# Will this change to a Trainium2 kernel pass its check?

The kernel runs 3 model parts in a row (bertb, ebf, cerebras) on the 8 cores of one Trainium2 chip. It is written with Tile and Bass and kept as a source tree under src/, which a build step joins into one file. The check builds it, runs it in the instruction-level simulator with the race detector on, and compares the outputs with a reference. The source before the change passes.

## The change

~~~diff
--- a/src/bertb/attend.py
+++ b/src/bertb/attend.py
@@ -1,6 +1,7 @@
 from src.bertb import project
-from src.bertb.config import SEG0, T
+from src.bertb.config import LOC, SEG0, T
 from src.bertb.project import windows
+from src.common import exchange
 from src.common.types import ACT, ALU, AX
 CHUNKS = (("a", 0, 256), ("a", 256, 512), ("a", 768, 512), ("b", 256, 480), ("b", 0, 256))
 N_KEY = T // 128
@@ -30,9 +31,9 @@
     nc, att = k.nc, k.s.att
     m, g = units(c)[u][1], unit0(c) + u
     nc.vector.wait_ge(att["mx"], 2 * g + 2)
-    if g >= 4:
-        nc.vector.wait_ge(att["rw"], g - 3)
-    nc.vector.tensor_reduce(k.t["nm"][0:m, g % 4 : g % 4 + 1], k.t["pm"][0:m, 2 * g % 8 : 2 * g % 8 + 2], AX.X, ALU.max, negate=True).then_inc(att["nm"], 1)
+    if g >= 8:
+        nc.vector.wait_ge(att["rw"], g - 7)
+    nc.vector.tensor_reduce(k.t["nm"][0:m, g % 8 : g % 8 + 1], k.t["pm"][0:m, 2 * g % 8 : 2 * g % 8 + 2], AX.X, ALU.max, negate=True).then_inc(att["nm"], 1)
 def turn(k, c, u):
     nc, att = k.nc, k.s.att
     m, g = units(c)[u][1], unit0(c) + u
@@ -40,7 +41,7 @@
     if u == 0 and c >= 2:
         nc.tensor.wait_ge(att["mv"], c - 1)
     row = k.arena.bank(mix_bank(c), 1, m, 128 * u, row0=64)
-    nc.tensor.matmul(row, k.t["nm"][0:m, g % 4 : g % 4 + 1], k.t["ident"][0:m, 0:m], start=True, stop=True).then_inc(att["rw"], 1)
+    nc.tensor.matmul(row, k.t["nm"][0:m, g % 8 : g % 8 + 1], k.t["ident"][0:m, 0:m], start=True, stop=True).then_inc(att["rw"], 1)
 def row_copy(k, c):
     head, q0, nq = CHUNKS[c]
     k.nc.scalar.wait_ge(k.s.att["rw"], unit0(c + 1))
@@ -101,11 +102,16 @@
             by = lambda ap: ap.rearrange("p (g r q) -> p g r q", g=3, r=8)
         op = nc.vector.tensor_tensor(out, by(num), by(t["kept"][:, half, 0:nq]), ALU.mult)
     op.then_inc(att["mv"], 1)
+HALVES = [(c, u, half) for c in range(len(CHUNKS)) for u in range(len(units(c))) for half in range(2)]
+EARLY = 8
+def step(j):
+    return (j - EARLY) * 27 // 20 if j < 28 else 2 * j - 28
 def ahead(c, i):
-    u = len(units(c))
-    if i < 8:
-        return [(score, c, j // 2, j % 2) for j in range(2 * u) if 8 * j // (2 * u) == i]
-    return [(turn, c, j) for j in range(u) if (j == u - 1) == (i == 9)]
+    out = [(score, *HALVES[j]) for j in range(EARLY, len(HALVES)) if step(j) == N_KEY * c + i]
+    if i >= 8 and c + 1 < len(CHUNKS):
+        u = len(units(c + 1))
+        out += [(turn, c + 1, j) for j in range(u) if (j == u - 1) == (i == 9)]
+    return out
 def run(k, item):
     item[0](k, *item[1:])
     if item[0] is score and item[3] == 1:
@@ -119,14 +125,15 @@
     nc.scalar.wait_ge(s.pe, n.pe)
     nc.vector.wait_ge(s.pe, n.pe)
     nc.vector.memset(k.t["mixa"][:, T:], 0.0)
-    for u in range(2):
-        run(k, (score, 0, u, 0))
-        run(k, (score, 0, u, 1))
-        project.values(k, n, u)
+    for c in range(3):
+        for half in HALVES[2 * c : 2 * c + 2]:
+            run(k, (score, *half))
+        project.values(k, n, c)
     turn(k, 0, 0)
     turn(k, 0, 1)
     row_copy(k, 0)
-    project.values(k, n, 2)
+    for half in HALVES[6:EARLY]:
+        run(k, (score, *half))
     nc.tensor.wait_ge(s.act, n.act + 3)
     n = n._replace(pe=n.pe + 3, act=n.act + 3)
     for c in range(len(CHUNKS)):
@@ -137,7 +144,7 @@
             if i == 1 and c:
                 inverse(k, n, c - 1)
                 mix(k, n, c - 1)
-            for item in ahead(c + 1, i) if c + 1 < len(CHUNKS) else ():
+            for item in ahead(c, i):
                 run(k, item)
             product(k, c, i)
             if i + 2 < N_KEY:
@@ -147,7 +154,7 @@
     inverse(k, n, c)
     mix(k, n, c)
     return n._replace(act=n.act + 2 * len(CHUNKS), dve=n.dve + 4)
-def windows_of_a(k, n):
+def send_a(k, n):
     nc, s, t = k.nc, k.s, k.t
     nc.gpsimd.wait_ge(s.att["mv"], 3)
     nc.gpsimd.wait_ge(s.pool, n.pool)
@@ -155,5 +162,13 @@
     nc.gpsimd.tensor_copy(send[:, :, 0:64], t["mixa"][:, 0:SEG0].rearrange("p (r q) -> p r q", r=8)).then_inc(s.pool, 1)
     segs = windows(t["mixa"], SEG0 - 4, 40).rearrange("p (g r) q -> p g r q", g=3)
     nc.gpsimd.tensor_copy(send[:, :, 64:].rearrange("p r (g q) -> p g r q", g=3), segs).then_inc(s.pool, 1)
+    nc.gpsimd.wait_ge(s.pool, n.pool + 2)
+    scatter(k, slice(0, 64), "mix0a")
     return n._replace(pool=n.pool + 2)
+def send_b(k):
+    k.nc.gpsimd.wait_ge(k.s.att["mv"], len(CHUNKS))
+    scatter(k, slice(64, 128), "mix0b")
+def scatter(k, rows, sem):
+    t = k.t
+    exchange.scatter(k, t["recv"][rows, :, 0:LOC], t["send"][rows].rearrange("p r q -> p (r q)"), sem, "R p (S f) -> S p R f")
 
--- a/src/bertb/config.py
+++ b/src/bertb/config.py
@@ -10,6 +10,7 @@
 SEG0 = 512
 LOC = 64 + SEGS * WIN
 TILES = ((0, 64), (64, 120))
+WIDE = 64 + 128
 HALF = LOC // 2
 EPS = 1e-5
 
--- a/src/bertb/ffn.py
+++ b/src/bertb/ffn.py
@@ -1,11 +1,16 @@
-from src.bertb.config import D, EPS, LOC, TILES
+from src.bertb.config import D, EPS, LOC, TILES, WIDE
 from src.bertb.plan import B_DOWN, B_O
 from src.common import norm, stream, transpose
 from src.common.types import ACT, ALU
 from src.common.vec import column
 ORDER = (1, 0)
+COLS = {0: slice(0, 64), 1: slice(64, WIDE)}
 def pair(k, bank, m):
     return k.arena.bank(bank, m, 1024).rearrange("p (b x) -> p b x", b=2)[:, :, 0:384]
+def pads(k, n):
+    for name in ("recv", "x1T", "hidT"):
+        k.nc.gpsimd.memset(k.t[name][:, :, LOC:], 0.0).then_inc(k.s.pool, 1)
+    return n._replace(pool=n.pool + 3)
 def halves(ap):
     return ap.rearrange("p (b x) -> p b x", b=2)
 def project(k, n):
@@ -15,20 +20,22 @@
     nc.tensor.wait_ge(s.first["rows0"], 32)
     nc.tensor.wait_ge(s.att["mx"], 2 * 16)
     for i in ORDER:
-        m = TILES[i][1]
+        m = (64, 128)[i]
         for b in range(2):
             ps = pair(k, 2 * i, m)[:, b]
-            nc.tensor.matmul(ps, t["ident"][0:m, 0:m], t["own"][0:m, i, 384 * b : 384 * b + 384], start=True, stop=False)
+            nc.tensor.matmul(ps, t["ident"][0 : TILES[i][1], 0:m], t["own"][0 : TILES[i][1], i, 384 * b : 384 * b + 384], start=True, stop=False)
             nc.tensor.matmul(ps, t["ones"][0:1, 0:m], t["rows0"][0:1, B_O + 384 * b : B_O + 384 * b + 384], start=False, stop=False)
     for w in wo:
         stream.arrived(nc.tensor, s, w)
-    nc.tensor.wait_ge(s.rx["mix0"], 16)
+    nc.tensor.wait_ge(s.rx["mix0a"], 16)
+    nc.tensor.wait_ge(s.rx["mix0b"], 16)
+    nc.tensor.wait_ge(s.pool, n.pool)
     for i in ORDER:
-        first, m = TILES[i]
+        m = (64, 128)[i]
         for r in range(8):
             for b in range(2):
                 op = nc.tensor.matmul(
-                    pair(k, 2 * i, m)[:, b], t["recv"][:, r, first : first + m], wo[r % 2].tensor[:, r // 2, 384 * b : 384 * b + 384], start=False, stop=r == 7
+                    pair(k, 2 * i, m)[:, b], t["recv"][:, r, COLS[i]], wo[r % 2].tensor[:, r // 2, 384 * b : 384 * b + 384], start=False, stop=r == 7
                 )
         op.then_inc(s.pe, 1)
     return n._replace(pe=n.pe + 2)
@@ -66,21 +73,21 @@
             nc.tensor.wait_ge(s.act, n.act + h - 3)
         ps = k.arena.bank(h % 4, 128, LOC)
         for c in range(6):
-            op = nc.tensor.matmul(ps, w.tensor[:, c, 128 * (h % 6) : 128 * (h % 6) + 128], t["x1T"][:, c, :], start=c == 0, stop=c == 5)
+            op = nc.tensor.matmul(ps, w.tensor[:, c, 128 * (h % 6) : 128 * (h % 6) + 128], t["x1T"][:, c, 0:LOC], start=c == 0, stop=c == 5)
         op.then_inc(s.pe, 1)
         nc.scalar.wait_ge(s.pe, n.pe + h + 1)
         bias = t["vec"][:, column("bertb_b_up") + h : column("bertb_b_up") + h + 1]
-        nc.scalar.activation(out=t["hidT"][:, h, :], in_=ps, func=ACT.Gelu_apprx_tanh, bias=bias).then_inc(s.act, 1)
+        nc.scalar.activation(out=t["hidT"][:, h, 0:LOC], in_=ps, func=ACT.Gelu_apprx_tanh, bias=bias).then_inc(s.act, 1)
     return n._replace(pe=n.pe + 24, act=n.act + 24)
 def down(k, n):
     nc, s, t = k.nc, k.s, k.t
     for i in ORDER:
-        first, m = TILES[i]
+        m = (64, 128)[i]
         for b in range(2):
             ps = pair(k, 4 + 2 * i, m)[:, b]
             nc.tensor.matmul(ps, t["ones"][0:1, 0:m], t["rows0"][0:1, B_DOWN + 384 * b : B_DOWN + 384 * b + 384], start=True, stop=False)
             for c in range(3):
-                x1 = t["x1T"][:, 3 * b + c, first : first + m]
+                x1 = t["x1T"][:, 3 * b + c, COLS[i]]
                 nc.tensor.matmul(ps[:, 128 * c : 128 * c + 128], x1, t["ident"][:], start=False, stop=False)
     for h in range(24):
         w = k.u[f"bertb_down{h // 6}"]
@@ -88,10 +95,10 @@
             stream.arrived(nc.tensor, s, w)
         nc.tensor.wait_ge(s.act, n.act + h + 1)
         for i in ORDER:
-            first, m = TILES[i]
+            m = (64, 128)[i]
             for b in range(2):
                 op = nc.tensor.matmul(
-                    pair(k, 4 + 2 * i, m)[:, b], t["hidT"][:, h, first : first + m], w.tensor[:, h % 6, 384 * b : 384 * b + 384], start=False, stop=h == 23
+                    pair(k, 4 + 2 * i, m)[:, b], t["hidT"][:, h, COLS[i]], w.tensor[:, h % 6, 384 * b : 384 * b + 384], start=False, stop=h == 23
                 )
             if h == 23 or (h % 6 == 5 and i == ORDER[1]):
                 op.then_inc(s.pe, 1)
--- a/src/bertb/plan.py
+++ b/src/bertb/plan.py
@@ -1,5 +1,5 @@
 from concourse import bass
-from src.bertb.config import D, HALF, LOC, T
+from src.bertb.config import D, HALF, LOC, T, WIDE
 from src.common import arena as A
 from src.common.stream import Unit, by_chunks
 from src.common.types import BF16, F32
@@ -15,8 +15,8 @@
         ("qbn", [64, PAD], BF16, 50016),
         ("qb", [128, 8 * HALF], BF16, 52608),
         ("vab", [128, 10, 2, 128], BF16, 54080),
-        ("recv", [128, 8, LOC], BF16, 59200),
-        ("rows0", [1, 2112], BF16, 62144),
+        ("recv", [128, 8, WIDE], BF16, 59200),
+        ("rows0", [1, 2112], BF16, 62272),
         ("own", [120, 2, D], BF16, 67136),
         ("gm_bm", [120, 2, D], BF16, 70208),
         ("pm", [128, 8], F32, 73280),
@@ -32,9 +32,9 @@
     ]
     ffn = [
         ("zhat", [120, 2, D], BF16, 15360),
-        ("x1T", [128, 6, LOC], BF16, 18432),
-        ("hidT", [128, 24, LOC], BF16, 20640),
-        ("tmp", [120, 2, D], F32, 29472),
+        ("x1T", [128, 6, WIDE], BF16, 18432),
+        ("hidT", [128, 24, WIDE], BF16, 20736),
+        ("tmp", [120, 2, D], F32, 29952),
     ]
     return A.table(arena, A.WORK, A.END, first + over_xs + ffn)
 PE_PROJECT, PE_VEC, PE_ATTEND, PE_OUT, PE_NORM, PE_UP, PE_DOWN, PE_END = 0, 16, 19, 22, 24, 28, 52, 57
--- a/src/cerebras/plan.py
+++ b/src/cerebras/plan.py
@@ -24,7 +24,7 @@
             ("qb_raw", [128, T], BF16, 12448),
             ("qb2", [128, 128], BF16, 12960),
             ("vc", [128, 2, T], BF16, 13216),
-            ("mask", [128, 3, T], BF16, 28320),
+            ("mask", [128, 3, T], BF16, 28448),
             ("prob2", [128, 3, T], BF16, 14240),
             ("prob2T", [128, 3, 2, 128], BF16, 15776),
             ("mix_own", [128, 384], BF16, 17312),
--- a/src/common/consts.py
+++ b/src/common/consts.py
@@ -6,7 +6,7 @@
         arena, A.CONST, A.DIAG,
         [
             ("ident", [128, 128], BF16, 0),
-            ("flip", [128, 120], BF16, 256),
+            ("flip", [128, 128], BF16, 256),
             ("ones", [128, 512], BF16, 512),
             ("vec", [128, 384], F32, 1536),
             ("vec_rows", [128, 3, 128], BF16, 3072),
@@ -26,7 +26,7 @@
     nc.gpsimd.memset(t["ident"][:], 0.0).then_inc(s.pool, 1)
     nc.gpsimd.memset(t["flip"][:], 0.0).then_inc(s.pool, 1)
     nc.gpsimd.wait_ge(s.pool, n.pool + 2)
-    for name, base, step, width in (("ident", 0, -1, 128), ("flip", -119, 1, 120)):
+    for name, base, step, width in (("ident", 0, -1, 128), ("flip", -119, 1, 128)):
         nc.gpsimd.affine_select(
             out=t[name][:], in_=t[name][:], compare_op=ALU.not_equal, fill=1.0, base=base, pattern=[[step, width]], channel_multiplier=1
         ).then_inc(s.pool, 1)
--- a/src/common/sems.py
+++ b/src/common/sems.py
@@ -13,7 +13,7 @@
     sent: object
     done: object
 ATT = ("sc", "mx", "nm", "rw", "rc", "st", "ex", "av", "mv")
-RX = ("mix0", "key0", "key1", "val0", "val1", "hand", "seg2", "mix2a", "mix2b", "row2a", "row2b", "sum2a", "sum2b", "out0", "out1", "out2a", "out2b")
+RX = ("mix0a", "mix0b", "key0", "key1", "val0", "val1", "hand", "seg2", "mix2a", "mix2b", "row2a", "row2b", "sum2a", "sum2b", "out0", "out1", "out2a", "out2b")
 FIRST = ("pid", "wk", "wq", "wv", "x0", "x1", "x2", "x3", "x4", "vec", "row", "rows0", "xpad", "own", "bcast", "pbpad", "row1", "row2", "vec2", "xs2", "ebf_bias0", "ebf_bias1")
 def alloc(tc):
     new = tc.alloc_semaphore
--- a/src/ebf/attend.py
+++ b/src/ebf/attend.py
@@ -13,7 +13,7 @@
         stream.arrived(nc.tensor, s, bias)
     if h >= 2:
         nc.tensor.wait_ge(att["ex"], ATT["ex"] + h - 1)
-    ps = k.arena.bank(2 * (h % 2), LOC, 768)
+    ps = k.arena.bank(2 * (h % 2), 128, 768)
     for g in range(3):
         window = bias.tensor[:, h % 6, 256 * g : 256 * g + 256].rearrange("p (r a i) -> p a r i", r=8, a=2)
         op = accumulate(nc, ps[:, 256 * g : 256 * g + 256], [(t["flip"][0:LOC, :], window)], start=g != 1, stop=False)
@@ -26,7 +26,7 @@
         op = accumulate(nc, ps[:, 256 * g : 256 * g + 256], [(rows_of(t["qT"], h)[:, h // 2, :], keys)], start=False, stop=g != 0)
     op.then_inc(att["sc"], 1)
     nc.vector.wait_ge(att["sc"], ATT["sc"] + h + 1)
-    nc.vector.tensor_reduce(t["max_sum"][:, h : h + 1], ps, AX.X, ALU.max, negate=True).then_inc(att["nm"], 1)
+    nc.vector.tensor_reduce(t["max_sum"][:, h : h + 1], ps[0:LOC], AX.X, ALU.max, negate=True).then_inc(att["nm"], 1)
 def exponential(k, n, h):
     nc, att, t = k.nc, k.s.att, k.t
     nc.scalar.wait_ge(att["nm"], ATT["nm"] + h + 1)
--- a/src/ebf/hand.py
+++ b/src/ebf/hand.py
@@ -4,7 +4,7 @@
 def emit(k, n):
     nc, s, t = k.nc, k.s, k.t
     m, x = 32, t["y1"][0:32, :]
-    nc.gpsimd.wait_ge(s.tx, 80)
+    nc.gpsimd.wait_ge(s.tx, 96)
     nc.gpsimd.wait_ge(s.dve, n.dve)
     nc.gpsimd.wait_ge(s.act, n.act)
     exchange.gather(k, k.dram["y1_all"][:, :], x, "seg2", "R p f -> S (R p) f")
--- a/src/ebf/merge.py
+++ b/src/ebf/merge.py
@@ -43,22 +43,23 @@
     nc.tensor.wait_ge(s.dve, n.dve)
     nc.tensor.wait_ge(s.act, n.act)
     for b in range(2):
-        ps = pair(k.arena, 4, OWN)[:, b]
+        ps = pair(k.arena, 4, 128)[:, b]
         part = slice(384 * b, 384 * b + 384)
         accumulate(nc, ps, [(t["sel"][:], t["y0"][0:LOC, 1, part])], stop=False)
-        accumulate(nc, ps, [(t["ones"][0:1, 0:OWN], t["rows1"][0:1, B_MERGE + 384 * b : B_MERGE + 384 * b + 384])], start=False, stop=False)
+        accumulate(nc, ps, [(t["ones"][0:1, 0:128], t["rows1"][0:1, B_MERGE + 384 * b : B_MERGE + 384 * b + 384])], start=False, stop=False)
     for g in range(3):
         for c in range(4 * g, 4 * g + 4):
             x = t["pairT"][:, c, :].rearrange("p (g q) -> p g q", g=3)
             op = accumulate(nc, k.arena.bank(g, 128, OWN, OWN * (c % 4)), [(t["dg3"][:, c, j, :], x[:, :, j : j + 32]) for j in range(3)])
         op.then_inc(s.pe, 1)
-        out = t["mT"][:, 4 * g : 4 * g + 4, :].rearrange("p c q -> p (c q)")
+        out = t["mT"][:, 4 * g : 4 * g + 4, 0:OWN]
         if g % 2:
             nc.scalar.wait_ge(s.pe, n.pe + g + 1)
-            nc.scalar.copy(out, k.arena.bank(g, 128, 4 * OWN)).then_inc(s.act, 1)
+            nc.scalar.copy(out, k.arena.bank(g, 128, 4 * OWN).rearrange("p (c q) -> p c q", c=4)).then_inc(s.act, 1)
         else:
             nc.vector.wait_ge(s.pe, n.pe + g + 1)
-            nc.vector.tensor_copy(out, k.arena.bank(g, 128, 4 * OWN)).then_inc(s.dve, 1)
+            nc.vector.tensor_copy(out, k.arena.bank(g, 128, 4 * OWN).rearrange("p (c q) -> p c q", c=4)).then_inc(s.dve, 1)
+    nc.tensor.wait_ge(s.pool, n.pool)
     for i in range(2):
         stream.arrived(nc.tensor, s, k.u[f"ebf_merge{i}"])
     for c in range(12):
@@ -66,7 +67,7 @@
             nc.tensor.wait_ge(s.act if c == 4 else s.dve, n.act + 1 if c == 4 else n.dve + 1 + c // 8)
         w = k.u[f"ebf_merge{c // 6}"].tensor[:, c % 6]
         for b in range(2):
-            op = accumulate(nc, pair(k.arena, 4, OWN)[:, b], [(t["mT"][:, c, :], w[:, 384 * b : 384 * b + 384])], start=False, stop=c == 11)
+            op = accumulate(nc, pair(k.arena, 4, 128)[:, b], [(t["mT"][:, c, :], w[:, 384 * b : 384 * b + 384])], start=False, stop=c == 11)
     op.then_inc(s.pe, 1)
     return n._replace(pe=n.pe + 4, dve=n.dve + 2, act=n.act + 1)
 
--- a/src/ebf/mlp.py
+++ b/src/ebf/mlp.py
@@ -35,22 +35,22 @@
         ps = k.arena.bank(h % 4, 128, OWN)
         accumulate(nc, ps, [(w.tensor[:, c, 128 * (h % 6) : 128 * (h % 6) + 128], t["h2T"][:, c, :]) for c in range(6)]).then_inc(s.pe, 1)
         nc.scalar.wait_ge(s.pe, n.pe + h + 1)
-        nc.scalar.activation(out=t["hid1T"][:, h, :], in_=ps, func=ACT.Silu, bias=bias[h]).then_inc(s.act, 1)
+        nc.scalar.activation(out=t["hid1T"][:, h, 0:OWN], in_=ps, func=ACT.Silu, bias=bias[h]).then_inc(s.act, 1)
     return n._replace(pe=n.pe + 12, act=n.act + 12)
 def down(k, n):
     nc, s, t = k.nc, k.s, k.t
     for b in range(2):
-        ps = pair(k.arena, 6, OWN)[:, b]
+        ps = pair(k.arena, 6, 128)[:, b]
         part = slice(384 * b, 384 * b + 384)
-        accumulate(nc, ps, [(t["ident"][0:OWN, 0:OWN], t["x2"][:, part])], stop=False)
-        accumulate(nc, ps, [(t["ones"][0:1, 0:OWN], t["rows1"][0:1, B_DOWN + 384 * b : B_DOWN + 384 * b + 384])], start=False, stop=False)
+        accumulate(nc, ps, [(t["ident"][0:OWN, :], t["x2"][:, part])], stop=False)
+        accumulate(nc, ps, [(t["ones"][0:1, 0:128], t["rows1"][0:1, B_DOWN + 384 * b : B_DOWN + 384 * b + 384])], start=False, stop=False)
     for h in range(12):
         w = k.u[f"ebf_down{h // 6}"]
         if h % 6 == 0:
             stream.arrived(nc.tensor, s, w)
         nc.tensor.wait_ge(s.act, n.act + h + 1)
         for b in range(2):
-            op = accumulate(nc, pair(k.arena, 6, OWN)[:, b], [(t["hid1T"][:, h, :], w.tensor[:, h % 6, 384 * b : 384 * b + 384])], start=False, stop=h == 11)
+            op = accumulate(nc, pair(k.arena, 6, 128)[:, b], [(t["hid1T"][:, h, :], w.tensor[:, h % 6, 384 * b : 384 * b + 384])], start=False, stop=h == 11)
     op.then_inc(s.pe, 1)
     n = n._replace(pe=n.pe + 12, act=n.act + 12)
     nc.vector.wait_ge(s.pe, n.pe + 1)
--- a/src/ebf/plan.py
+++ b/src/ebf/plan.py
@@ -36,7 +36,7 @@
             ("diag_g", [LOC, LOC], F32, 27840),
             ("gated", [128, 12, MID], BF16, 22112),
             ("pairT", [128, 12, MID], BF16, 24576),
-            ("mT", [128, 12, OWN], BF16, 15392),
+            ("mT", [128, 12, 128], BF16, 15392),
             ("ones_f", [128, 128], F32, 27328),
             ("prob", [128, 2, D], BF16, 29344),
             ("probT", [128, 2, 6, 128], BF16, 32416),
@@ -47,16 +47,16 @@
             ("hgT", [128, 6, LOC], BF16, 57056),
             ("key_own", [128, 6, OWN], BF16, 58496),
             ("value_own", [OWN, D], BF16, 59648),
-            ("qT", [128, 6, LOC], BF16, 61184),
+            ("qT", [128, 6, 128], BF16, 61184),
             ("x2", [OWN, D], BF16, 65792),
             ("xhat2", [OWN, D], BF16, 67328),
             ("h2T", [128, 6, OWN], BF16, 68864),
-            ("hid1T", [128, 12, OWN], BF16, 70016),
+            ("hid1T", [128, 12, 128], BF16, 18464),
             ("y1", [OWN, D], BF16, 61184),
             ("hand_all", [128, 8, 6, 32], BF16, 62720),
-            ("max_sum", [LOC, 24], F32, 27232),
-            ("sel", [LOC, OWN], BF16, 27040),
-            ("ha_own", [128, 6, OWN], BF16, 68864),
+            ("max_sum", [LOC, 24], F32, 28320),
+            ("sel", [LOC, 128], BF16, 27040),
+            ("ha_own", [128, 6, 128], BF16, 68672),
             ("xhat3", [32, D], BF16, 54080),
             ("hand_own", [128, 6, 32], BF16, 58496),
         ],
--- a/src/ebf/project.py
+++ b/src/ebf/project.py
@@ -29,12 +29,13 @@
     w = k.u["ebf_v"]
     stream.arrived(nc.tensor, s, w)
     nc.tensor.wait_ge(s.first["row1"], 48)
-    nc.vector.tensor_copy(t["ha_own"][:].rearrange("p c (g q) -> p c g q", g=3), t["haT"][:].rearrange("p c (g q) -> p c g q", g=3)[:, :, :, 4:36]).then_inc(s.dve, 1)
+    nc.vector.tensor_copy(t["ha_own"][:, :, 0:OWN].rearrange("p c (g q) -> p c g q", g=3), t["haT"][:].rearrange("p c (g q) -> p c g q", g=3)[:, :, :, 4:36]).then_inc(s.dve, 1)
     nc.tensor.wait_ge(s.dve, n.dve + 1)
+    nc.tensor.wait_ge(s.pool, n.pool)
     for b in range(2):
-        ps = pair(k.arena, 6, OWN)[:, b]
+        ps = pair(k.arena, 6, 128)[:, b]
         part = slice(384 * b, 384 * b + 384)
-        accumulate(nc, ps, [(t["ones"][0:1, 0:OWN], t["rows1"][0:1, B_V + 384 * b : B_V + 384 * b + 384])], stop=False)
+        accumulate(nc, ps, [(t["ones"][0:1, 0:128], t["rows1"][0:1, B_V + 384 * b : B_V + 384 * b + 384])], stop=False)
         accumulate(nc, ps, [(t["ha_own"][:, c, :], w.tensor[:, c, part]) for c in range(6)], start=False).then_inc(s.pe, 1)
     nc.vector.wait_ge(s.pe, n.pe + 1)
     nc.vector.tensor_copy(t["value_own"][:, 0:384], pair(k.arena, 6, OWN)[:, 0]).then_inc(s.dve, 1)
@@ -43,7 +44,7 @@
     return n._replace(pe=n.pe + 2, dve=n.dve + 2, act=n.act + 1)
 def send(k, n):
     nc, s, t = k.nc, k.s, k.t
-    nc.gpsimd.wait_ge(s.tx, 16)
+    nc.gpsimd.wait_ge(s.tx, 32)
     for i in range(2):
         nc.gpsimd.wait_ge(s.dve, n.dve - 3 + i)
         nc.gpsimd.wait_ge(s.act, n.act - 3 + 2 * i)
@@ -66,6 +67,6 @@
         ps = k.arena.bank(6 + m % 2, 128, LOC)
         accumulate(nc, ps, [(w.tensor[:, c, 128 * m : 128 * m + 128], t["haT"][:, c, :]) for c in range(6)]).then_inc(s.pe, 1)
         nc.scalar.wait_ge(s.pe, n.pe + m + 1)
-        nc.scalar.activation(out=t["qT"][:, m, :], in_=ps, func=ACT.Identity, bias=bias[m], scale=0.125).then_inc(s.act, 1)
+        nc.scalar.activation(out=t["qT"][:, m, 0:LOC], in_=ps, func=ACT.Identity, bias=bias[m], scale=0.125).then_inc(s.act, 1)
     return n._replace(pe=n.pe + 6, act=n.act + 6)
 
--- a/src/ebf/taps.py
+++ b/src/ebf/taps.py
@@ -1,6 +1,6 @@
 from src.common.types import ALU
 from src.common.vec import column
-from src.ebf.config import LOC, own
+from src.ebf.config import LOC, OWN, own
 def gate(k, n):
     k.nc.gpsimd.wait_ge(k.s.dve, n.dve)
     k.nc.gpsimd.wait_ge(k.s.pool, n.pool)
@@ -16,7 +16,15 @@
     return n._replace(pool=n.pool + 13)
 def select(k, n):
     k.nc.gpsimd.memset(k.t["ones_f"][:], 1.0).then_inc(k.s.pool, 1)
-    k.nc.gpsimd.tensor_copy(k.t["sel"][:].rearrange("p (g q) -> p g q", g=3), own(k.t["ident"][0:LOC, 0:LOC])).then_inc(k.s.pool, 1)
+    for name, first in (("sel", OWN), ("ha_own", OWN), ("qT", LOC)):
+        k.nc.gpsimd.memset(k.t[name][..., first:], 0.0).then_inc(k.s.pool, 1)
+    k.nc.gpsimd.wait_ge(k.s.pool, n.pool + 4)
+    k.nc.gpsimd.tensor_copy(k.t["sel"][:, 0:OWN].rearrange("p (g q) -> p g q", g=3), own(k.t["ident"][0:LOC, 0:LOC])).then_inc(k.s.pool, 1)
+    return n._replace(pool=n.pool + 5)
+def late_pads(k, n):
+    k.nc.gpsimd.wait_ge(k.s.dve, n.dve)
+    for name in ("mT", "hid1T"):
+        k.nc.gpsimd.memset(k.t[name][:, :, OWN:], 0.0).then_inc(k.s.pool, 1)
     return n._replace(pool=n.pool + 2)
 def diagonals(k, out, first, taps):
     t, shape = k.t, [128, taps, 128]
--- a/src/schedule.py
+++ b/src/schedule.py
@@ -55,10 +55,9 @@
     n = vec.transpose(nc, s, n, k.arena, t["vec_rows"], t["ident"], t["vec"], 0)
     n = taps.gate(k, n)
     n = attend.emit(k, n)
-    n = attend.windows_of_a(k, n)
-    nc.gpsimd.wait_ge(s.att["mv"], len(attend.CHUNKS))
-    nc.gpsimd.wait_ge(s.pool, n.pool)
-    exchange.scatter(k, t["recv"][:], t["send"][:].rearrange("p r q -> p (r q)"), "mix0", "R p (S f) -> S p R f")
+    n = attend.send_a(k, n)
+    attend.send_b(k)
+    n = ffn.pads(k, n)
     n = taps.merge(k, n)
     n = ffn.project(k, n)
     nc.sync.wait_ge(s.pe, n.pe)
@@ -79,6 +78,7 @@
     output.send(k, n)
     n = gate.up(k, n)
     n = gate.scale(k, n)
+    n = taps.late_pads(k, n)
     n = ebf_project.queries(k, n)
     n = ebf_attend.emit(k, n)
     k.nc.sync.wait_ge(k.s.dve, n.dve)
@@ -110,7 +110,7 @@
         cer_output.send(k, n, i)
     for i in range(2):
         exchange.collect(k, "out2" + "ab"[i], 1)
-    exchange.leave(k, 13, output.SENDS + ebf_output.SENDS + 2)
+    exchange.leave(k, 14, output.SENDS + ebf_output.SENDS + 2)
 def store(tc, outs, dram, t):
     nc = tc.nc
     with tc.If(nc.partition_id() == 0):
~~~

## Review

The diff widens mT, qT, sel, ha_own and hid1T in src/ebf/plan.py and moves hid1T to 18464, max_sum to 28320 and ha_own to 68672. This look asks which other tiles of that table have bytes in those ranges.

~~~text
$ cat -n src/ebf/plan.py | sed -n '1,75p'
1	from concourse import bass
2	from src.bertb import plan as before
3	from src.common import arena as A
4	from src.common.stream import Unit, by_chunks
5	from src.common.types import BF16, F32
6	from src.ebf.config import D, LOC, MID, OWN
7	PE_NORM = before.PE_END
8	PE_KEYS = PE_NORM + 2
9	PE_VALUES = PE_KEYS + 6
10	PE_GATE = PE_VALUES + 2
11	PE_QUERIES = PE_GATE + 27
12	PE_ATTEND = PE_QUERIES + 6
13	PE_PROJECT = PE_ATTEND + 7
14	PE_MERGE = PE_PROJECT + 8
15	PE_NORM_M = PE_MERGE + 4
16	PE_UP = PE_NORM_M + 2
17	PE_DOWN = PE_UP + 12
18	PE_HAND = PE_DOWN + 1
19	PE_END = PE_HAND + 1
20	B_V, B_MERGE, B_DOWN = 0, 768, 1536
21	PB = 1552
22	def tensors(arena):
23	    diagonals = A.table(arena, A.DIAG, A.WORK, [("dg7", [128, 12, 7, 128], BF16, 0), ("dg3", [128, 12, 3, 128], BF16, 21504)])
24	    return diagonals | A.table(
25	        arena, A.WORK, A.END,
26	        [
27	            ("rows1", [1, 2304], BF16, 0),
28	            ("mixn", [128, D], BF16, 4608),
29	            ("mixT1", [128, 6, LOC], BF16, 6144),
30	            ("aT", [128, 12, LOC], BF16, 9632),
31	            ("uT", [128, 12, LOC], BF16, 12512),
32	            ("cT", [128, 12, LOC], BF16, 15392),
33	            ("sq", [128, 12, LOC], BF16, 18272),
34	            ("mean_g", [128, LOC], F32, 21152),
35	            ("var_g", [LOC, 2], F32, 21632),
36	            ("diag_g", [LOC, LOC], F32, 27840),
37	            ("gated", [128, 12, MID], BF16, 22112),
38	            ("pairT", [128, 12, MID], BF16, 24576),
39	            ("mT", [128, 12, OWN], BF16, 15392),
40	            ("ones_f", [128, 128], F32, 27328),
41	            ("prob", [128, 2, D], BF16, 29344),
42	            ("probT", [128, 2, 6, 128], BF16, 32416),
43	            ("key_all", [128, 8, 6, OWN], BF16, 35648),
44	            ("value_all", [128, 6, D], BF16, 44864),
45	            ("xhat", [LOC, D], BF16, 54080),
46	            ("haT", [128, 6, LOC], BF16, 55616),
47	            ("hgT", [128, 6, LOC], BF16, 57056),
48	            ("key_own", [128, 6, OWN], BF16, 58496),
49	            ("value_own", [OWN, D], BF16, 59648),
50	            ("qT", [128, 6, LOC], BF16, 61184),
51	            ("x2", [OWN, D], BF16, 65792),
52	            ("xhat2", [OWN, D], BF16, 67328),
53	            ("h2T", [128, 6, OWN], BF16, 68864),
54	            ("hid1T", [128, 12, OWN], BF16, 70016),
55	            ("y1", [OWN, D], BF16, 61184),
56	            ("hand_all", [128, 8, 6, 32], BF16, 62720),
57	            ("max_sum", [LOC, 24], F32, 27232),
58	            ("sel", [LOC, OWN], BF16, 27040),
59	            ("ha_own", [128, 6, OWN], BF16, 68864),
60	            ("xhat3", [32, D], BF16, 54080),
61	            ("hand_own", [128, 6, 32], BF16, 58496),
62	        ],
63	    )
64	def units(ins, pbpad, pid):
65	    w = lambda name, c0, c1: ins[f"ebf_w_{name}"][:, c0:c1].rearrange("(k p) n -> p k n", p=128)
66	    rows = lambda name, r0, r1: ins[f"ebf_w_{name}"][r0:r1, :].rearrange("(k p) n -> p k n", p=128)
67	    out = [
68	        Unit("ebf_k", [128, 6, D], by_chunks(w("k", 0, D), 3), PE_VALUES),
69	        Unit("ebf_v", [128, 6, D], by_chunks(w("v", 0, D), 3), PE_GATE),
70	    ]
71	    for b, done in ((2, 6), (3, 12), (0, 19), (1, 26)):
72	        out.append(Unit(f"ebf_in{b}", [128, 6, D], by_chunks(w("in", D * b, D * b + D), 3), PE_GATE + done))
73	    out.append(Unit("ebf_q", [128, 6, D], by_chunks(w("q", 0, D), 3), PE_ATTEND))
74	    for b in range(2):
75	        window = lambda q: bass.AP(pbpad, pid * -32 + (736 - 256 * (2 - q) + 6 * b * PB), [[1, 40], [PB, 6], [1, D]])
~~~

The table shows mT now ends at 18464 over cT and sq, hid1T covers 18464 to 21536 over sq and mean_g, qT ends at 62720, and ha_own covers 68672 to 70208. This look, from the schedule.py hunks, asks where select stands among the phases and the sends.

~~~text
$ cat -n src/schedule.py | sed -n '28,107p'
28	        pid = nc.sync.partition_id()
29	        units = stream.place(arena, bertb_plan.units(ins) + ebf_plan.units(ins, dram["pbpad"], pid) + cer_plan.units(ins, pid))
30	        k = Kernel(nc, sems.alloc(tc), t, units, arena, ins, dram)
31	        done = {(k.s.done, 1): [dram["y0"][:]], (k.s.done, 2): [dram["y1"][:]], (k.s.done, 3): [t["y2_all0"][:]]}
32	        rest = [x[:] for name, x in t.items() if name != "y2_all0"] + [u.tensor[:] for u in units.values()]
33	        done[k.s.done, 4] = rest + [arena.psum[:]] + [dram[x][:] for x in ("y1_all", "xpad", "pbpad")]
34	        with tc.tile_critical(name="stack", done=done):
35	            n = bertb(k, pid)
36	            n = ebf(k, n, pid)
37	            cerebras(k, n, pid)
38	        store(tc, outs, dram, t)
39	def bertb(k, pid):
40	    nc, s, t = k.nc, k.s, k.t
41	    n = Counts()
42	    consts.load_id(nc, s, t)
43	    load.first_act(k)
44	    load.first_sync(k)
45	    n = consts.emit(nc, s, n, t)
46	    load.rows_sync(k)
47	    load.own_sync(k, pid)
48	    vec.load(nc, s, k.ins, t["vec_rows"])
49	    cer_load.columns(k, pid)
50	    ebf_load.position_bias(k)
51	    stream.load(nc, s, [u for u in k.u.values() if u.after <= bertb_plan.PE_OUT])
52	    n = project.frames(k, n)
53	    n = project.emit(k, n)
54	    n = project.half_of_b(k, n)
55	    n = vec.transpose(nc, s, n, k.arena, t["vec_rows"], t["ident"], t["vec"], 0)
56	    n = taps.gate(k, n)
57	    n = attend.emit(k, n)
58	    n = attend.windows_of_a(k, n)
59	    nc.gpsimd.wait_ge(s.att["mv"], len(attend.CHUNKS))
60	    nc.gpsimd.wait_ge(s.pool, n.pool)
61	    exchange.scatter(k, t["recv"][:], t["send"][:].rearrange("p r q -> p (r q)"), "mix0", "R p (S f) -> S p R f")
62	    n = taps.merge(k, n)
63	    n = ffn.project(k, n)
64	    nc.sync.wait_ge(s.pe, n.pe)
65	    ebf_load.rows(k)
66	    stream.load(nc, s, [u for u in k.u.values() if bertb_plan.PE_OUT < u.after <= ebf_plan.PE_ATTEND])
67	    n = ffn.norm_a(k, n)
68	    before_up = n
69	    ffn.up(k, n)
70	    n = ffn.down(k, before_up)
71	    n = ffn.norm_m(k, n, 1, bertb_plan.PE_END - 1)
72	    return taps.select(k, n)
73	def ebf(k, n, pid):
74	    n = norm_in.emit(k, n)
75	    n = ebf_project.keys(k, n)
76	    n = ebf_project.values(k, n)
77	    ebf_project.send(k, n)
78	    n = ffn.norm_m(k, n, 0, bertb_plan.PE_END)
79	    output.send(k, n)
80	    n = gate.up(k, n)
81	    n = gate.scale(k, n)
82	    n = ebf_project.queries(k, n)
83	    n = ebf_attend.emit(k, n)
84	    k.nc.sync.wait_ge(k.s.dve, n.dve)
85	    cer_load.rows(k, pid)
86	    stream.load(k.nc, k.s, [u for u in k.u.values() if u.after > ebf_plan.PE_ATTEND])
87	    n = merge.project(k, n)
88	    n = merge.emit(k, n)
89	    n = mlp.norm_m(k, n)
90	    before_up = n
91	    mlp.up(k, n)
92	    n = mlp.down(k, before_up)
93	    n = hand.emit(k, n)
94	    ebf_output.send(k, n)
95	    exchange.collect(k, "out0", output.SENDS)
96	    return n
97	def cerebras(k, n, pid):
98	    n = cer_load.masks(k, n)
99	    cer_load.residual(k, pid)
100	    n = cer_project.gains(k, n)
101	    n = cer_project.emit(k, n)
102	    n = cer_attend.emit(k, n)
103	    n = cer_out.emit(k, n)
104	    n = cer_mlp.norm_m(k, n)
105	    exchange.collect(k, "out1", ebf_output.SENDS)
106	    n = cer_mlp.up(k, n)
107	    n = cer_mlp.down(k, n)
~~~

The schedule shows select at line 72 ahead of the ebf sends at line 77, while norm_m for tile 0 comes at line 78. In the diff's plan tmp spans 29952 to 36096, past 35648 where key_all begins. This look, in src/bertb/ffn.py, asks who touches tmp and on which waits.

~~~text
$ cat -n src/bertb/ffn.py | sed -n '34,113p'
34	    return n._replace(pe=n.pe + 2)
35	def norm_a(k, n):
36	    nc, s, t = k.nc, k.s, k.t
37	    gain = [t["vec"][:, column("bertb_g_a") + c : column("bertb_g_a") + c + 1] for c in range(6)]
38	    bias = [t["vec"][:, column("bertb_b_a") + c : column("bertb_b_a") + c + 1] for c in range(6)]
39	    for o, i in enumerate(ORDER):
40	        m = TILES[i][1]
41	        nc.vector.wait_ge(s.pe, n.pe - 1 + o)
42	        norm.stats(nc, s, n.dve + 3 * o, n.pool + 3 * o, pair(k, 2 * i, m), t["stat"], m, 16 * i, EPS, t["par"])
43	    for o, i in enumerate(ORDER):
44	        m = TILES[i][1]
45	        nc.scalar.wait_ge(s.pool, n.pool + 3 * o + 3)
46	        norm.normalize(nc, s, halves(t["zhat"][0:m, i, :]), pair(k, 2 * i, m), t["stat"], m, 16 * i)
47	    for o, i in enumerate(ORDER):
48	        first, m = TILES[i]
49	        outs = [t["x1T"][:, c, first : first + m] for c in range(6)]
50	        nc.tensor.wait_ge(s.act, n.act + o + 1)
51	        transpose.to_psum(nc, s, k.arena, t["zhat"][:, i, :], t["ident"], m, (4 + 2 * o, 5 + 2 * o))
52	        nc.vector.wait_ge(s.pe, n.pe + 2 * o + 1)
53	        transpose.out_dve(nc, s, k.arena, outs, gain, bias, m, 4 + 2 * o)
54	        nc.scalar.wait_ge(s.pe, n.pe + 2 * o + 2)
55	        transpose.out_act(nc, s, k.arena, outs, gain, bias, m, 5 + 2 * o)
56	    return n._replace(dve=n.dve + 12, pool=n.pool + 6, act=n.act + 8, pe=n.pe + 4)
57	def up(k, n):
58	    nc, s, t = k.nc, k.s, k.t
59	    nc.tensor.wait_ge(s.dve, n.dve)
60	    nc.tensor.wait_ge(s.act, n.act)
61	    for h in range(24):
62	        w = k.u[f"bertb_up{h // 6}"]
63	        if h % 6 == 0:
64	            stream.arrived(nc.tensor, s, w)
65	        if h >= 4:
66	            nc.tensor.wait_ge(s.act, n.act + h - 3)
67	        ps = k.arena.bank(h % 4, 128, LOC)
68	        for c in range(6):
69	            op = nc.tensor.matmul(ps, w.tensor[:, c, 128 * (h % 6) : 128 * (h % 6) + 128], t["x1T"][:, c, :], start=c == 0, stop=c == 5)
70	        op.then_inc(s.pe, 1)
71	        nc.scalar.wait_ge(s.pe, n.pe + h + 1)
72	        bias = t["vec"][:, column("bertb_b_up") + h : column("bertb_b_up") + h + 1]
73	        nc.scalar.activation(out=t["hidT"][:, h, :], in_=ps, func=ACT.Gelu_apprx_tanh, bias=bias).then_inc(s.act, 1)
74	    return n._replace(pe=n.pe + 24, act=n.act + 24)
75	def down(k, n):
76	    nc, s, t = k.nc, k.s, k.t
77	    for i in ORDER:
78	        first, m = TILES[i]
79	        for b in range(2):
80	            ps = pair(k, 4 + 2 * i, m)[:, b]
81	            nc.tensor.matmul(ps, t["ones"][0:1, 0:m], t["rows0"][0:1, B_DOWN + 384 * b : B_DOWN + 384 * b + 384], start=True, stop=False)
82	            for c in range(3):
83	                x1 = t["x1T"][:, 3 * b + c, first : first + m]
84	                nc.tensor.matmul(ps[:, 128 * c : 128 * c + 128], x1, t["ident"][:], start=False, stop=False)
85	    for h in range(24):
86	        w = k.u[f"bertb_down{h // 6}"]
87	        if h % 6 == 0:
88	            stream.arrived(nc.tensor, s, w)
89	        nc.tensor.wait_ge(s.act, n.act + h + 1)
90	        for i in ORDER:
91	            first, m = TILES[i]
92	            for b in range(2):
93	                op = nc.tensor.matmul(
94	                    pair(k, 4 + 2 * i, m)[:, b], t["hidT"][:, h, first : first + m], w.tensor[:, h % 6, 384 * b : 384 * b + 384], start=False, stop=h == 23
95	                )
96	            if h == 23 or (h % 6 == 5 and i == ORDER[1]):
97	                op.then_inc(s.pe, 1)
98	    return n._replace(pe=n.pe + 29, act=n.act + 24)
99	def norm_m(k, n, i, pe):
100	    nc, s, t = k.nc, k.s, k.t
101	    m = TILES[i][1]
102	    col = lambda c: t["stat"][0:m, 16 * i + c : 16 * i + c + 1]
103	    ps, tmp = pair(k, 4 + 2 * i, m), t["tmp"][0:m, i, :]
104	    nc.vector.wait_ge(s.first["bcast"], 32)
105	    nc.vector.wait_ge(s.pe, pe)
106	    norm.stats(nc, s, n.dve, n.pool, ps, t["stat"], m, 16 * i, EPS, t["par"], shift=False)
107	    nc.vector.wait_ge(s.dve, n.dve + 3)
108	    nc.vector.scalar_tensor_tensor(halves(tmp), ps, col(norm.MEAN), halves(t["gm_bm"][0:m, 0, :]), ALU.subtract, ALU.mult).then_inc(s.dve, 1)
109	    nc.vector.wait_ge(s.dve, n.dve + 4)
110	    nc.vector.wait_ge(s.pool, n.pool + 2)
111	    nc.vector.scalar_tensor_tensor(t["y0"][0:m, i, :], tmp, col(norm.RSTD), t["gm_bm"][0:m, 1, :], ALU.mult, ALU.add).then_inc(s.dve, 1)
112	    return n._replace(dve=n.dve + 5, pool=n.pool + 2)
~~~

The schedule shows the mix0 scatter of bertb going through exchange, whose file has not been listed. This look asks where exchange is defined and which files call its scatter, gather and collect, and which wait on rx or tx.

~~~text
$ grep -rnE 'exchange\.|def (gather|scatter|collect|leave|enter|send)|s\.tx|s\.rx' src
src/ebf/output.py:3:def send(k, n):
src/ebf/output.py:6:    for rank, to_rank0 in exchange.arms(k):
src/ebf/hand.py:7:    nc.gpsimd.wait_ge(s.tx, 80)
src/ebf/hand.py:10:    exchange.gather(k, k.dram["y1_all"][:, :], x, "seg2", "R p f -> S (R p) f")
src/ebf/hand.py:23:    exchange.gather(k, t["hand_all"][:].rearrange("p r c q -> p r (c q)"), t["hand_own"][:].rearrange("p c q -> p (c q)"), "hand", "R p f -> S p R f")
src/ebf/project.py:44:def send(k, n):
src/ebf/project.py:46:    nc.gpsimd.wait_ge(s.tx, 16)
src/ebf/project.py:52:        exchange.gather(k, to, mine, f"key{i}", "R p f -> S p R f")
src/ebf/project.py:57:        exchange.gather(k, t["value_all"][:, :, part], t["value_own"][:, part], f"val{i}", "R (g i) f -> S (R i) g f", g=6)
src/ebf/attend.py:23:        nc.tensor.wait_ge(s.rx[f"key{h // 6}"], 16)
src/ebf/attend.py:62:        nc.tensor.wait_ge(s.rx[f"val{h // 6}"], 16)
src/schedule.py:61:    exchange.scatter(k, t["recv"][:], t["send"][:].rearrange("p r q -> p (r q)"), "mix0", "R p (S f) -> S p R f")
src/schedule.py:95:    exchange.collect(k, "out0", output.SENDS)
src/schedule.py:105:    exchange.collect(k, "out1", ebf_output.SENDS)
src/schedule.py:112:        exchange.collect(k, "out2" + "ab"[i], 1)
src/schedule.py:113:    exchange.leave(k, 13, output.SENDS + ebf_output.SENDS + 2)
src/common/exchange.py:4:def scatter(k, out, in_, sem, pattern):
src/common/exchange.py:5:    k.nc.gpsimd.remote_dma_broadcast_einops(out, in_, remote_sem=k.s.rx[sem], local_sem=k.s.tx, rearrange=pattern)
src/common/exchange.py:6:def gather(k, out, in_, sem, pattern, **sizes):
src/common/exchange.py:7:    k.nc.gpsimd.remote_dma_broadcast_einops(out, in_, remote_sem=k.s.rx[sem], local_sem=k.s.tx, repeat=pattern, sizes=sizes or None)
src/common/exchange.py:14:        def send(out, in_, sem):
src/common/exchange.py:16:                out_ap=out, in_ap=in_, remote_sem=k.s.rx[sem], local_sem=k.s.sent, pid=to.pnc, routing_id=to.rid, dma_engine_mask=mask
src/common/exchange.py:19:def collect(k, sem, count):
src/common/exchange.py:22:            k.nc.gpsimd.wait_ge(k.s.rx[sem], count * sum(engines(r) for r in range(N_CORE)))
src/common/exchange.py:24:def leave(k, broadcasts, sends):
src/common/exchange.py:27:    k.nc.gpsimd.wait_ge(k.s.tx, ARRIVED * broadcasts)
src/cerebras/output.py:3:def send(k, n, i):
src/cerebras/output.py:6:    for rank, to_rank0 in exchange.arms(k):
src/cerebras/mlp.py:16:        nc.vector.wait_ge(s.rx["row2" + "ab"[i]], 16)
src/cerebras/mlp.py:72:        exchange.scatter(k, t["sum_all"][:, :, i, :], t["part"][:, i, :], "sum2" + "ab"[i], "R p (S c) -> S p R c")
src/cerebras/mlp.py:81:    nc.tensor.wait_ge(s.rx["sum2" + "ab"[i]], 16)
src/cerebras/project.py:10:    nc.vector.wait_ge(s.rx["hand"], 16)
src/cerebras/project.py:11:    nc.scalar.wait_ge(s.rx["hand"], 16)
src/cerebras/attend.py:38:        exchange.gather(k, t["mix_all"][:, :, part], t["mix_own"][:, part], sem, "R p f -> S p R f")
src/cerebras/load.py:32:    k.nc.sync.wait_ge(k.s.rx["seg2"], 16)
src/cerebras/out.py:15:        nc.tensor.wait_ge(s.rx["mix2a" if i == 0 else "mix2b"], 16)
src/cerebras/out.py:24:        exchange.gather(k, t["row_all"][:, :, i, :].bitcast(F32), t["row_own"][:, i, :].bitcast(F32), "row2" + "ab"[i], "R p f -> S p R f")
src/bertb/output.py:3:def send(k, n):
src/bertb/output.py:6:    for rank, to_rank0 in exchange.arms(k):
src/bertb/ffn.py:25:    nc.tensor.wait_ge(s.rx["mix0"], 16)
~~~

Line 103 of norm_m gives tmp slice i, so tile 1 uses 33024 to 36096, and lines 108 and 111 write and read it on the vector engine; the grep gives exchange.py and project.py line 52 as the key gather. This look at src/ebf/project.py asks what stands before that gather and where it writes.

~~~text
$ cat -n src/ebf/project.py | sed -n '1,60p'
1	from src.common import exchange, stream
2	from src.common.mm import accumulate, cols, pair
3	from src.common.types import ACT, ALU
4	from src.common.vec import column
5	from src.ebf.config import D, LOC, OWN, own
6	from src.ebf.plan import B_V
7	def keys(k, n):
8	    nc, s, t = k.nc, k.s, k.t
9	    w = k.u["ebf_k"]
10	    stream.arrived(nc.tensor, s, w)
11	    nc.tensor.wait_ge(s.dve, n.dve - 3)
12	    nc.tensor.wait_ge(s.act, n.act - 3)
13	    bias = cols(t["vec"], column("ebf_b_k"), 6)
14	    for m in range(6):
15	        if m >= 2:
16	            nc.tensor.wait_ge(s.act if m % 2 else s.dve, (n.act if m % 2 else n.dve) + m // 2)
17	        ps = k.arena.bank(2 + m % 2, 128, LOC)
18	        accumulate(nc, ps, [(w.tensor[:, c, 128 * m : 128 * m + 128], t["haT"][:, c, :]) for c in range(6)]).then_inc(s.pe, 1)
19	        dst = t["key_own"][:, m, :].rearrange("p (g q) -> p g q", g=3)
20	        if m % 2:
21	            nc.scalar.wait_ge(s.pe, n.pe + m + 1)
22	            nc.scalar.activation(out=dst, in_=own(ps), func=ACT.Identity, bias=bias[m]).then_inc(s.act, 1)
23	        else:
24	            nc.vector.wait_ge(s.pe, n.pe + m + 1)
25	            nc.vector.tensor_scalar(dst, own(ps), bias[m], None, ALU.add).then_inc(s.dve, 1)
26	    return n._replace(pe=n.pe + 6, dve=n.dve + 3, act=n.act + 3)
27	def values(k, n):
28	    nc, s, t = k.nc, k.s, k.t
29	    w = k.u["ebf_v"]
30	    stream.arrived(nc.tensor, s, w)
31	    nc.tensor.wait_ge(s.first["row1"], 48)
32	    nc.vector.tensor_copy(t["ha_own"][:].rearrange("p c (g q) -> p c g q", g=3), t["haT"][:].rearrange("p c (g q) -> p c g q", g=3)[:, :, :, 4:36]).then_inc(s.dve, 1)
33	    nc.tensor.wait_ge(s.dve, n.dve + 1)
34	    for b in range(2):
35	        ps = pair(k.arena, 6, OWN)[:, b]
36	        part = slice(384 * b, 384 * b + 384)
37	        accumulate(nc, ps, [(t["ones"][0:1, 0:OWN], t["rows1"][0:1, B_V + 384 * b : B_V + 384 * b + 384])], stop=False)
38	        accumulate(nc, ps, [(t["ha_own"][:, c, :], w.tensor[:, c, part]) for c in range(6)], start=False).then_inc(s.pe, 1)
39	    nc.vector.wait_ge(s.pe, n.pe + 1)
40	    nc.vector.tensor_copy(t["value_own"][:, 0:384], pair(k.arena, 6, OWN)[:, 0]).then_inc(s.dve, 1)
41	    nc.scalar.wait_ge(s.pe, n.pe + 2)
42	    nc.scalar.copy(t["value_own"][:, 384:], pair(k.arena, 6, OWN)[:, 1]).then_inc(s.act, 1)
43	    return n._replace(pe=n.pe + 2, dve=n.dve + 2, act=n.act + 1)
44	def send(k, n):
45	    nc, s, t = k.nc, k.s, k.t
46	    nc.gpsimd.wait_ge(s.tx, 16)
47	    for i in range(2):
48	        nc.gpsimd.wait_ge(s.dve, n.dve - 3 + i)
49	        nc.gpsimd.wait_ge(s.act, n.act - 3 + 2 * i)
50	        part = slice(3 * i, 3 * i + 3)
51	        to, mine = t["key_all"][:, :, part].rearrange("p r m q -> p r (m q)"), t["key_own"][:, part].rearrange("p m q -> p (m q)")
52	        exchange.gather(k, to, mine, f"key{i}", "R p f -> S p R f")
53	    nc.gpsimd.wait_ge(s.dve, n.dve)
54	    nc.gpsimd.wait_ge(s.act, n.act)
55	    for i in range(2):
56	        part = slice(384 * i, 384 * i + 384)
57	        exchange.gather(k, t["value_all"][:, :, part], t["value_own"][:, part], f"val{i}", "R (g i) f -> S (R i) g f", g=6)
58	def queries(k, n):
59	    nc, s, t = k.nc, k.s, k.t
60	    w = k.u["ebf_q"]
~~~

The gather has local dve, act and tx waits ahead of it, and writes key_all in bytes that the diff's tmp reaches. No wait there tells of another core's norm_m. This look asks where the library defines the broadcast and whether it makes senders wait on receivers.

~~~text
$ grep -rnE 'remote_dma_broadcast|rendezvous|remote_sem' lib/concourse
(library or docs, not printed)
~~~

The grep gave the wrapper of remote_dma_broadcast_einops, which begins at line 811 of lib/concourse/bass.py, and did not show whether a sender waits for its receivers. This look reads that wrapper to ask what its semaphores and any barrier argument mean for a receiver still using the bytes.

~~~text
$ cat -n lib/concourse/bass.py | sed -n '800,870p'
(library or docs, not printed)
~~~

The wrapper hands the semaphores on to its base class, with two optional barrier arguments that exchange.py lines 5 and 7 leave out; it did not show whether the write itself waits on receivers. This look asks what docs say of remote writes, the receiver's buffer and ordering under the race detector.

~~~text
$ grep -rnE 'remote_dma_broadcast|[Rr]emote (write|DMA).*(race|order|receiv|wait)|receiver.*(buffer|read|ready|free)|other cores?.*race' docs
(library or docs, not printed)
~~~

The docs grep did not settle how such a write is ordered against a receiver still using the bytes. Next, since the diff deepens the run-ahead of scores, this look at the score hunk asks which waits guard the pm and nm slots.

~~~text
$ cat -n src/bertb/attend.py | sed -n '5,68p'
5	CHUNKS = (("a", 0, 256), ("a", 256, 512), ("a", 768, 512), ("b", 256, 480), ("b", 0, 256))
6	N_KEY = T // 128
7	N_UNIT = sum(-(-q // 128) for _, _, q in CHUNKS)
8	RING = 4
9	def units(c):
10	    _, q0, nq = CHUNKS[c]
11	    return [(q0 + u, min(128, nq - u)) for u in range(0, nq, 128)]
12	def unit0(c):
13	    return sum(len(units(i)) for i in range(c))
14	def mix_bank(c):
15	    return 7 - c % 2
16	def score(k, c, u, half):
17	    nc, att = k.nc, k.s.att
18	    head, (q, m) = CHUNKS[c][0], units(c)[u]
19	    j = 2 * (unit0(c) + u) + half
20	    banks = k.arena.bank(2 * (j % 2), m, 1024).rearrange("p (b x) -> p b x", b=2)
21	    if j >= 2:
22	        nc.tensor.wait_ge(att["mx"], j - 1)
23	    for b in range(2):
24	        key = 640 * half + 320 * b
25	        op = nc.tensor.matmul(banks[:, b, 0:320], k.t[f"q{head}"][:, q : q + m], k.t[f"k{head}"][:, key : key + 320], start=True, stop=True)
26	    op.then_inc(att["sc"], 1)
27	    nc.vector.wait_ge(att["sc"], j + 1)
28	    nc.vector.tensor_reduce(k.t["pm"][0:m, j % 8 : j % 8 + 1], banks[:, :, 0:320], AX.XY, ALU.max).then_inc(att["mx"], 1)
29	def negate(k, c, u):
30	    nc, att = k.nc, k.s.att
31	    m, g = units(c)[u][1], unit0(c) + u
32	    nc.vector.wait_ge(att["mx"], 2 * g + 2)
33	    if g >= 4:
34	        nc.vector.wait_ge(att["rw"], g - 3)
35	    nc.vector.tensor_reduce(k.t["nm"][0:m, g % 4 : g % 4 + 1], k.t["pm"][0:m, 2 * g % 8 : 2 * g % 8 + 2], AX.X, ALU.max, negate=True).then_inc(att["nm"], 1)
36	def turn(k, c, u):
37	    nc, att = k.nc, k.s.att
38	    m, g = units(c)[u][1], unit0(c) + u
39	    nc.tensor.wait_ge(att["nm"], g + 1)
40	    if u == 0 and c >= 2:
41	        nc.tensor.wait_ge(att["mv"], c - 1)
42	    row = k.arena.bank(mix_bank(c), 1, m, 128 * u, row0=64)
43	    nc.tensor.matmul(row, k.t["nm"][0:m, g % 4 : g % 4 + 1], k.t["ident"][0:m, 0:m], start=True, stop=True).then_inc(att["rw"], 1)
44	def row_copy(k, c):
45	    head, q0, nq = CHUNKS[c]
46	    k.nc.scalar.wait_ge(k.s.att["rw"], unit0(c + 1))
47	    k.nc.scalar.copy(k.t[f"q{head}"][64:65, q0 : q0 + nq], k.arena.bank(mix_bank(c), 1, nq, row0=64)).then_inc(k.s.att["rc"], 1)
48	def turned(k, c, i):
49	    nc, att = k.nc, k.s.att
50	    head, q0, nq = CHUNKS[c]
51	    e = N_KEY * c + i
52	    if i == 0:
53	        nc.tensor.wait_ge(att["rc"], c + 1)
54	    if e >= 2:
55	        nc.tensor.wait_ge(att["ex"], e - 1)
56	    nc.tensor.matmul(
57	        k.arena.bank(4 + e % 2, 128, nq), k.t[f"k{head}"][:, 128 * i : 128 * i + 128], k.t[f"q{head}"][:, q0 : q0 + nq], start=True, stop=True
58	    ).then_inc(att["st"], 1)
59	def exponential(k, c, i):
60	    nc, att = k.nc, k.s.att
61	    nq, e = CHUNKS[c][2], N_KEY * c + i
62	    nc.scalar.wait_ge(att["st"], e + 1)
63	    if e >= RING:
64	        nc.scalar.wait_ge(att["av"], e - RING + 1)
65	    nc.scalar.activation(out=k.t["pt"][:, e % RING, 0:nq], in_=k.arena.bank(4 + e % 2, 128, nq), func=ACT.Exp).then_inc(att["ex"], 1)
66	def product(k, c, i):
67	    nc, att = k.nc, k.s.att
68	    head, _, nq = CHUNKS[c]
~~~

Attend lines 21 to 35 show score guarded by mx and nm slots guarded by rw; the diff's step order puts the matching turn ahead of each negate. The width of nm and the tiles under x1T, hidT and recv were not shown, so this look at src/bertb/plan.py asks for both.

~~~text
$ cat -n src/bertb/plan.py | sed -n '1,45p'
1	from concourse import bass
2	from src.bertb.config import D, HALF, LOC, T
3	from src.common import arena as A
4	from src.common.stream import Unit, by_chunks
5	from src.common.types import BF16, F32
6	PAD = T + 8
7	def tensors(arena):
8	    first = [
9	        ("xs", [128, 10, D], BF16, 0),
10	        ("xT", [128, 6, PAD], BF16, 15360),
11	        ("wkqv", [128, 3, 6, 192], BF16, 30816),
12	        ("ka", [128, T], BF16, 42336),
13	        ("kb", [128, T], BF16, 44896),
14	        ("qa", [128, T], BF16, 47456),
15	        ("qbn", [64, PAD], BF16, 50016),
16	        ("qb", [128, 8 * HALF], BF16, 52608),
17	        ("vab", [128, 10, 2, 128], BF16, 54080),
18	        ("recv", [128, 8, LOC], BF16, 59200),
19	        ("rows0", [1, 2112], BF16, 62144),
20	        ("own", [120, 2, D], BF16, 67136),
21	        ("gm_bm", [120, 2, D], BF16, 70208),
22	        ("pm", [128, 8], F32, 73280),
23	        ("nm", [128, 16], BF16, 73312),
24	        ("y0", [120, 2, D], BF16, 73568),
25	    ]
26	    over_xs = [
27	        ("pt", [128, 4, 512], BF16, 0),
28	        ("mixa", [64, PAD], BF16, 4096),
29	        ("send", [128, 8, LOC], BF16, 6688),
30	        ("rinv", [64, 512], F32, 9632),
31	        ("kept", [64, 2, 480], F32, 11680),
32	    ]
33	    ffn = [
34	        ("zhat", [120, 2, D], BF16, 15360),
35	        ("x1T", [128, 6, LOC], BF16, 18432),
36	        ("hidT", [128, 24, LOC], BF16, 20640),
37	        ("tmp", [120, 2, D], F32, 29472),
38	    ]
39	    return A.table(arena, A.WORK, A.END, first + over_xs + ffn)
40	PE_PROJECT, PE_VEC, PE_ATTEND, PE_OUT, PE_NORM, PE_UP, PE_DOWN, PE_END = 0, 16, 19, 22, 24, 28, 52, 57
41	ATT = {"sc": 32, "mx": 32, "nm": 16, "rw": 16, "rc": 5, "st": 50, "ex": 50, "av": 50, "mv": 5}
42	B_KQV, B_O, B_DOWN = 0, 576, 1344
43	def units(ins):
44	    wo, up, down = ins["bertb_w_o"], ins["bertb_w_up"], ins["bertb_w_down"]
45	    lo, hi = slice(0, 64), slice(64, 128)
~~~

Lines 10, 23 and 33 to 38 showed nm 16 wide and x1T and hidT lying inside xT; recv becomes 59200 to 62272, where rows0 now begins. Hazards that stay include tmp against key_all, and late_pads against cT, sq and mean_g. This grep over src asks who names these tiles.

~~~text
$ grep -rnE '\["(cT|sq|mean_g|tmp|key_all|mT|hid1T)"\]' src
src/ebf/mlp.py:38:        nc.scalar.activation(out=t["hid1T"][:, h, :], in_=ps, func=ACT.Silu, bias=bias[h]).then_inc(s.act, 1)
src/ebf/mlp.py:53:            op = accumulate(nc, pair(k.arena, 6, OWN)[:, b], [(t["hid1T"][:, h, :], w.tensor[:, h % 6, 384 * b : 384 * b + 384])], start=False, stop=h == 11)
src/ebf/project.py:51:        to, mine = t["key_all"][:, :, part].rearrange("p r m q -> p r (m q)"), t["key_own"][:, part].rearrange("p m q -> p (m q)")
src/ebf/merge.py:55:        out = t["mT"][:, 4 * g : 4 * g + 4, :].rearrange("p c q -> p (c q)")
src/ebf/merge.py:69:            op = accumulate(nc, pair(k.arena, 4, OWN)[:, b], [(t["mT"][:, c, :], w[:, 384 * b : 384 * b + 384])], start=False, stop=c == 11)
src/ebf/gate.py:42:    nc.vector.tensor_scalar(t["mean_g"][:], k.arena.bank(4, 128, LOC), 1.0 / CH, None, ALU.mult).then_inc(s.dve, 1)
src/ebf/gate.py:44:    nc.vector.tensor_tensor(t["cT"][:], t["uT"][:], everywhere(t["mean_g"][:]), ALU.subtract).then_inc(s.dve, 1)
src/ebf/gate.py:46:    nc.vector.tensor_tensor(t["sq"][:], t["cT"][:], t["cT"][:], ALU.mult).then_inc(s.dve, 1)
src/ebf/gate.py:51:    accumulate(nc, var, [(t["sq"][:, c, :], t["ones"][:, 0:1]) for c in range(12)]).then_inc(s.pe, 1)
src/ebf/gate.py:61:    nc.vector.tensor_tensor(t["cT"][:], t["cT"][:], everywhere(k.arena.bank(4, 128, LOC)), ALU.mult).then_inc(s.dve, 1)
src/ebf/gate.py:66:        nc.vector.tensor_scalar(t["uT"][:, c, :], t["cT"][:, c, :], gain[c], bias[c], ALU.mult, ALU.add).then_inc(s.dve, 1)
src/ebf/gate.py:68:        nc.scalar.activation(out=t["uT"][:, c, :], in_=t["cT"][:, c, :], func=ACT.Identity, bias=bias[c], scale=gain[c]).then_inc(s.act, 1)
src/ebf/attend.py:25:        keys = rows_of(t["key_all"], h)[:, :, h // 2, 32 * g : 32 * g + 32].rearrange("p r (a i) -> p a r i", a=2)
src/bertb/ffn.py:103:    ps, tmp = pair(k, 4 + 2 * i, m), t["tmp"][0:m, i, :]
~~~

The grep over src gave norm_m as the one function using tmp and project.py line 51 as the one naming key_all for a send. It also gave gate.py line 68, a scalar read of cT, while late_pads waits on s.dve alone. This look asks whether a later vector operation orders that read.

~~~text
$ cat -n src/ebf/gate.py | sed -n '34,90p'
34	    k.nc.tensor.wait_ge(k.s.act, n.act + 12)
35	    ones = k.t["ones"][:, 0:128]
36	    accumulate(k.nc, k.arena.bank(4, 128, LOC), [(ones, k.t["uT"][:, c, :]) for c in range(12)]).then_inc(k.s.pe, 1)
37	def everywhere(stat):
38	    return stat.unsqueeze(1).broadcast_to([128, 12, LOC])
39	def center(k, n):
40	    nc, s, t = k.nc, k.s, k.t
41	    nc.vector.wait_ge(s.pe, n.pe + SUM_AT + 1)
42	    nc.vector.tensor_scalar(t["mean_g"][:], k.arena.bank(4, 128, LOC), 1.0 / CH, None, ALU.mult).then_inc(s.dve, 1)
43	    nc.vector.wait_ge(s.dve, n.dve + 1)
44	    nc.vector.tensor_tensor(t["cT"][:], t["uT"][:], everywhere(t["mean_g"][:]), ALU.subtract).then_inc(s.dve, 1)
45	    nc.vector.wait_ge(s.dve, n.dve + 2)
46	    nc.vector.tensor_tensor(t["sq"][:], t["cT"][:], t["cT"][:], ALU.mult).then_inc(s.dve, 1)
47	def variance(k, n):
48	    nc, s, t = k.nc, k.s, k.t
49	    nc.tensor.wait_ge(s.dve, n.dve + 3)
50	    var = k.arena.bank(5, LOC, 1)
51	    accumulate(nc, var, [(t["sq"][:, c, :], t["ones"][:, 0:1]) for c in range(12)]).then_inc(s.pe, 1)
52	    nc.vector.wait_ge(s.pe, n.pe + VAR_AT + 2)
53	    nc.vector.tensor_scalar(t["var_g"][:, 0:1], var, 1.0 / CH, EPS, ALU.mult, ALU.add).then_inc(s.dve, 1)
54	    nc.gpsimd.wait_ge(s.dve, n.dve + 4)
55	    nc.gpsimd.tensor_tensor(t["var_g"][:, 1:2], t["var_g"][:, 0:1], t["par"][0:LOC, 4:5], ALU.pow).then_inc(s.pool, 1)
56	    nc.vector.wait_ge(s.pool, n.pool + 1)
57	    nc.vector.tensor_scalar(t["diag_g"][:], t["ident"][0:LOC, 0:LOC], t["var_g"][:, 1:2], None, ALU.mult).then_inc(s.dve, 1)
58	def scale(k, n):
59	    nc, s, t = k.nc, k.s, k.t
60	    nc.vector.wait_ge(s.pe, n.pe)
61	    nc.vector.tensor_tensor(t["cT"][:], t["cT"][:], everywhere(k.arena.bank(4, 128, LOC)), ALU.mult).then_inc(s.dve, 1)
62	    gain, bias = cols(t["vec"], column("ebf_g_s"), 12), cols(t["vec"], column("ebf_b_s"), 12)
63	    nc.vector.wait_ge(s.dve, n.dve + 1)
64	    nc.scalar.wait_ge(s.dve, n.dve + 1)
65	    for c in range(7):
66	        nc.vector.tensor_scalar(t["uT"][:, c, :], t["cT"][:, c, :], gain[c], bias[c], ALU.mult, ALU.add).then_inc(s.dve, 1)
67	    for c in range(7, 12):
68	        nc.scalar.activation(out=t["uT"][:, c, :], in_=t["cT"][:, c, :], func=ACT.Identity, bias=bias[c], scale=gain[c]).then_inc(s.act, 1)
69	    nc.vector.wait_ge(s.dve, n.dve + 8)
70	    nc.vector.wait_ge(s.act, n.act + 5)
71	    for side, edge in ((2, slice(0, 4)), (3, slice(LOC - 4, LOC))):
72	        nc.vector.tensor_scalar(t["uT"][:, :, edge], t["uT"][:, :, edge], t["par"][:, side : side + 1], None, ALU.mult).then_inc(s.dve, 1)
73	    return n._replace(dve=n.dve + 10, act=n.act + 5)
~~~

Lines 69 to 73 of src/ebf/gate.py show the vector engine waiting for the scalar reads of cT before the last two dve increments, so the late_pads wait covers cT and mean_g. The tmp and key_all overlap between cores remains without a wait that orders it. The check is to say whether the race detector reports that pair or something else.

## Verdict

1. The change widens x1T and hidT, so tmp moves from 29472 to 29952; its end moves from 35616 to 29952 + 6144 (2x768 values of 4 bytes in each partition) = 36096. key_all (src/ebf/plan.py line 43) begins at 35648 from the same A.WORK. Before, tmp ended 32 bytes below it; now 448 bytes are shared.
2. norm_m for tile 1 (src/bertb/ffn.py lines 103 to 111) writes and reads tmp from 33024 to 36096, including these bytes, on the vector engine.
3. The key gather (src/ebf/project.py lines 46 to 52) writes key_all on every core. Its tx, dve and act waits are local to the sender. The last earlier exchange is mix0a and mix0b, which precede norm_m. The r=0 block, likely rank 0's send, can reach a peer still in norm_m. exchange.py passes no barrier. This likely fires.
4. Score order: turns precede the negates that wait on rw; nm has 16 columns. Closed.
5. late_pads: gate.py lines 69 to 72 make dve follow the scalar reads of cT. Closed.
6. recv ends at 62272, where rows0 starts; rows0 ends at 66496, below own. Closed.
7. Open: the PSUM bank of project.values moved before turn, the mask move to 28448, and the detector's own code, none of which were read. All weigh less than step 3.

Forecast: data race.

## The check

~~~text
tile_stack_bertb_ebf_cerebras.py: 41 modules, 1903 lines
E   concourse.bass_interp.WorkerRaceCondition: Worker process crashed during simulation: 3 (exit code 1), 5 (exit code 1), 6 (exit code 1), 7 (exit code 1), 8 (exit code 1)
E   Worker 3 raised bass_rust.RaceCondition: Multi-core race on timed_kernel/key_all_147: prior op issued by core 2, current op issued by core 0 (detected on core 2)
E   WRITE(timed_kernel/key_all_147) without proper synchronization with prior op READ(timed_kernel/tmp_128) which is core 2 DVE instruction #111, but this WRITE is only synchronized with core 2 DVE instructions through #94.
E   Prior Instruction I-1858 : DVE TensorScalarPtr wait:S[pool]>=51 out=[dt.bfloat16@timed_kernel/y0_119_set+768:[[1536, 120], [1, 768]]] in=[dt.float32@timed_kernel/tmp_128_set+768:[[1536, 120], [1, 768]], dt.float32@timed_kernel/stat_103_set+30:[[32, 120], [1, 1]], dt.bfloat16@timed_kernel/gm_bm_116_set+768:[[1536, 120], [1, 768]]] op0=AluOpType.mult reverse0=False op1=AluOpType.add reverse1=False apply_transpose=False is_tensor_scalar_addr=False is_scalar_tensor_tensor=True is_tensor_tensor_scan=False negate_second_output=False  update:S[dve]++1 layer=timed_kernel
E   Current Instruction I-1980 :  PL RemoteDMABroadcastHostgenTriggerAnt wait:S[act]>=64 out=[dt.bfloat16@timed_kernel/key_all_147_set:[[4608, 128], [576, 8], [1, 288]]] in=[dt.bfloat16@timed_kernel/key_own_152_set:[[576, 128], [1, 288]]] contiguous_bytes=576 remote_sem=146 remote_sem_name=rx_key0 local_sem_update=SyncUpdate(sync_type='semaphore', id=162, ant_name='tx', update_mode='sem-add-imm', update_value=16, update_reg=None) src_stride_d=0 src_stride_i=262144 src_stride_j=0 dst_stride_s=1152 dst_stride_i=262144 dst_stride_j=0 dim_i=128 dim_j=1 dst_shared=False cce=0 cce_dtype=0 replica_group_size=8 port_peer_only=False  layer=timed_kernel
E   Prior READ AP: PhysicalAccessPattern(ap=[[1536, 120], [1, 768]], offset=768, dtype=dt.float32, dynamic_ap_info=None, memref='timed_kernel/tmp_128', memsetref='timed_kernel/tmp_128_set', shape_register=None, bass_ap=None)
E   Current WRITE AP: PhysicalAccessPattern(ap=[[4608, 128], [1, 288]], offset=0, dtype=dt.bfloat16, dynamic_ap_info=None, memref='timed_kernel/key_all_147', memsetref='timed_kernel/key_all_147_set', shape_register=None, bass_ap=None)
E   Shadow view of prior READ:1079
E   Shadow view of current WRITE:1413
E   Prior Instruction Traceback:
E     File "test_sim_stack_bertb_ebf_cerebras.py", line 1161, in test_tile_stack_bertb_ebf_cerebras
E       _rtest()
E     File "test_sim_stack_bertb_ebf_cerebras.py", line 867, in test_tile_stack_bertb_ebf_cerebras
E       _ret = tile_stack_bertb_ebf_cerebras_kernel(tc, ins, outs)
E     File "src/main.py:15, in tile_stack_bertb_ebf_cerebras_kernel
E       schedule__run(tc, ins, outs)
E     File "src/schedule.py:35, in schedule__run
E       n = schedule__bertb(k, pid)
E     File "src/schedule.py:70, in schedule__bertb
E       n = bertb_ffn__norm_m(k, n, 1, bertb_plan__PE_END - 1)
E     File "src/bertb/ffn.py:118, in bertb_ffn__norm_m
E       nc.vector.scalar_tensor_tensor(t["y0"][0:m, i, :], tmp, col(common_norm__RSTD), t["gm_bm"][0:m, 1, :], common_types__ALU.mult, common_types__ALU.add).then_inc(s.dve, 1)
E   Current Instruction Traceback:
E     File "test_sim_stack_bertb_ebf_cerebras.py", line 1161, in test_tile_stack_bertb_ebf_cerebras
E       _rtest()
E     File "test_sim_stack_bertb_ebf_cerebras.py", line 867, in test_tile_stack_bertb_ebf_cerebras
E       _ret = tile_stack_bertb_ebf_cerebras_kernel(tc, ins, outs)
E     File "src/main.py:15, in tile_stack_bertb_ebf_cerebras_kernel
E       schedule__run(tc, ins, outs)
E     File "src/schedule.py:36, in schedule__run
E       n = schedule__ebf(k, n, pid)
E     File "src/schedule.py:76, in schedule__ebf
E       ebf_project__send(k, n)
E     File "src/ebf/project.py:53, in ebf_project__send
E       common_exchange__gather(k, to, mine, f"key{i}", "R p f -> S p R f")
E     File "src/common/exchange.py:7, in common_exchange__gather
E       k.nc.gpsimd.remote_dma_broadcast_einops(out, in_, remote_sem=k.s.rx[sem], local_sem=k.s.tx, repeat=pattern, sizes=sizes or None)
E     File "concourse/bass.py", line 830, in remote_dma_broadcast_einops
E   (The other workers' errors are in this exception's `raised`, and on stderr.)
1 failed
~~~

## Finding the cause

The run answered that the pair tmp and key_all is the one reported: a DVE read of tmp on core 2 against the key0 broadcast of core 0. This patch moves tmp back to 29472, where slice 0 shares 480 bytes with hidT. The question is whether norm_m's wait on PE_END orders that sharing in the detector's view.

The detector names a write of key_all by core 0 (I-1980, key0, project.py line 53) against a read of tmp by core 2's DVE (I-1858, ffn.py line 118, norm_m of tile 1). The broadcast of core 0 waits on its own tx, dve and act counts, and core 2's DVE is ordered for it through #94 while the read is #111. The change set it off in src/bertb/plan.py: the wider x1T and hidT pushed tmp from 29472 to 29952, so tmp slice 1 ends at 29952 + 6144 = 36096, past key_all at 35648. At 29472 tmp ends at 35616. Slice 0 then starts inside hidT, which ends at 29952, but norm_m of tile 0 waits for PE_END, after the last hidT matmul; slice 1 starts at 32544, clear of hidT.

~~~diff
--- a/src/bertb/plan.py
+++ b/src/bertb/plan.py
@@ -34,7 +34,7 @@
         ("zhat", [120, 2, D], BF16, 15360),
         ("x1T", [128, 6, WIDE], BF16, 18432),
         ("hidT", [128, 24, WIDE], BF16, 20736),
-        ("tmp", [120, 2, D], F32, 29952),
+        ("tmp", [120, 2, D], F32, 29472),
     ]
     return A.table(arena, A.WORK, A.END, first + over_xs + ffn)
 PE_PROJECT, PE_VEC, PE_ATTEND, PE_OUT, PE_NORM, PE_UP, PE_DOWN, PE_END = 0, 16, 19, 22, 24, 28, 52, 57
~~~

The race between tmp and key_all likely disappears, since tmp then ends below key_all. The sharing with the tail of hidT is likely ordered by the PE_END wait of norm_m for tile 0. The kernel likely passes with the wider tiles and the split scatter kept.

~~~text
tile_stack_bertb_ebf_cerebras.py: 41 modules, 1903 lines
Relative error of output 0 in the simulator: 3.541e-03
Relative error of output 1 in the simulator: 5.658e-03
Relative error of output 2 in the simulator: 6.308e-03
1 passed
~~~

## Why

In src/bertb/plan.py the wider x1T and hidT pushed tmp from 29472 to 29952, so it ended at 36096, past 35648, where src/ebf/plan.py places key_all. The failed run printed a RaceCondition: core 0's key0 broadcast into key_all was not ordered after core 2's DVE read of tmp in norm_m for tile 1. The waits before that broadcast in src/ebf/project.py are on the sender's own tx, dve and act. With only tmp moved back to 29472, ending at 35616, the check passed; slice 0 then shares 480 bytes with hidT, and norm_m for tile 0 waits for PE_END, after the last hidT matmul.

In these runs, tmp reaching into key_all failed under the sender's local waits, and what held was tmp ending below key_all.

Read before the verdict: src/ebf/plan.py:1-75, src/schedule.py:28-107, src/bertb/ffn.py:34-113, src/ebf/project.py:1-60, lib/concourse/bass.py:800-870, src/bertb/attend.py:5-68, src/bertb/plan.py:1-45, src/ebf/gate.py:34-90.
